# Will this change to a Trainium2 kernel pass its check?

The kernel runs 3 model parts in a row (gpt2xl, stablelm, starcoder3) on the 8 cores of one Trainium2 chip. It is written with Tile and Bass and kept as a source tree under src/, which a build step joins into one file. The check builds it, runs it in the instruction-level simulator with the race detector on, and compares the outputs with a reference. The source before the change passes.

## The change

~~~diff
--- a/src/common/consts.py
+++ b/src/common/consts.py
@@ -14,8 +14,7 @@
     g.memset(m.minus_half, -0.5)
     g.memset(m.V[:, :, :, 64:65], 1.0)
     for t in m.KTr:
-        m.nc.scalar.copy(t[64:65, :, :].rearrange("p s t -> p (s t)").rearrange("p (n e) -> p n e", e=128),
-                         m.ones[64:65, :].unsqueeze(1).to_broadcast([1, 12, 128]))
+        m.nc.vector.memset(t[64:65, :, :], 1.0)
 def rows(queue, stage, vector, at, n):
     full = n // 128
     queue.dma_start(stage[at:at + full, :], vector[0:full * 128].rearrange("(r c) -> r c", c=128))
--- a/src/common/exchange.py
+++ b/src/common/exchange.py
@@ -1,10 +1,24 @@
+from concourse import mybir
+from concourse.replica_groups import get_cc_xor_peer_info
 CHIP = [list(range(8))]
-def opened(m, outs, sems=1):
-    return m.tc.collective(replica_groups=CHIP, sems=sems, shared_outs=outs)
+def opened(m, outs, sems=1, to_one=False):
+    return m.tc.collective(replica_groups=CHIP, sems=sems, shared_outs=outs, alternate_barrier_sems=to_one)
 def gather(m, cc, slot, out, src, pattern, **sizes):
     inc = cc.remote_dma_broadcast_einops(out, src, remote_sem=cc.sems[slot], repeat=pattern, sizes=sizes)
     cc.wait_inc(cc.sems[slot], inc, acquire=[out])
 def scatter(m, cc, slot, out, src, pattern, **sizes):
     inc = cc.remote_dma_broadcast_einops(out, src, remote_sem=cc.sems[slot], rearrange=pattern, sizes=sizes)
     cc.wait_inc(cc.sems[slot], inc, acquire=[out])
+def to_rank0(m, cc, slot, out, dst, src):
+    peers = [get_cc_xor_peer_info(rank, rank) for rank in range(8)]
+    total = sum(p.peer_dma_mask.bit_count() for p in peers[1:])
+    for arm in m.tc.SwitchCoreId([mybir.EngineType.Pool]):
+        rank = arm.logical % 8
+        if rank:
+            peer = get_cc_xor_peer_info(arm.logical, rank, node_id_4=arm.node_id_4)
+            cc.remote_dma(dst(rank), src, remote_sem=cc.sems[slot], pid=peer.peer_pid, routing_id=peer.peer_routing_id,
+                          dma_engine_mask=peer.peer_dma_mask)
+        else:
+            cc.wait_entry_barrier(synchronizes=[out])
+            cc.wait_inc(cc.sems[slot], total, acquire=[out])
 
--- a/src/common/flip.py
+++ b/src/common/flip.py
@@ -18,11 +18,12 @@
                 o[1] = o[1] or mark
     s.last(m.pe, src, m.ident)
     return out
-def scaled(m, s, flipped, dst, gains, biases, *free):
-    first, marks = flipped[0][2], {}
+def scaled(m, s, flipped, dst, gains, biases, *free, first=None):
+    first, marks = first or m.dve, {}
+    other = m.act if first is m.dve else m.dve
     for k, (ps, mark, bank) in enumerate(flipped):
         r, out = ps.shape[0], dst(k)
-        line = m.dve if bank is first else m.act
+        line = first if bank is flipped[0][2] else other
         line.wait(mark, *free)
         if line is m.dve:
             inst = m.nc.vector.tensor_scalar(out, ps, gains(k, r), biases(k, r), ALU.mult, ALU.add)
--- a/src/common/stream.py
+++ b/src/common/stream.py
@@ -5,14 +5,14 @@
         self.m, self.n = m, 0
         self.slots = [Line(m, f"load{i}", None, step=16) for i in range(RING)]
         m.lines += self.slots
-    def load(self, s, dst, parts, *after, reads=()):
-        slot = self.slots[self.n % RING]
+    def load(self, s, dst, parts, *after, reads=(), by=None):
+        slot, line = self.slots[self.n % RING], by or self.m.sp
         self.n += 1
         if slot.n:
-            self.m.sp.wait((slot, slot.n, slot.part))
-        self.m.sp.wait(*after)
+            line.wait(slot.mark())
+        line.wait(*after)
         for to, src in parts:
-            mark = slot.tick(self.m.nc.sync.dma_start(to, src))
+            mark = slot.tick(line.e.dma_start(to, src))
         s.last(slot, dst, *reads)
         return mark
 def tiled(dst, src):
--- a/src/common/tables.py
+++ b/src/common/tables.py
@@ -11,6 +11,7 @@
     m.minus_half = p("minus_half", "K", 1792, [128, 1], F32)
     m.stage2 = p("stage2", "K", 4032, [80, 128])
     m.silu_free = [(), ()]
-    for name, shape in (("y0all", [768, 1600]), ("y1all", [256, 2048]), ("y2all", [24, 3072])):
-        setattr(m, name, m.nc.dram_tensor(name, shape, BF16)[:, :])
+    m.y0all = [m.nc.dram_tensor(f"y0all{h}", [8, 48, 1600], BF16)[:, :, :] for h in range(2)]
+    m.y1all = m.nc.dram_tensor("y1all", [8, 32, 2048], BF16)[:, :, :]
+    m.y2all = m.nc.dram_tensor("y2all", [24, 3072], BF16)[:, :]
 
--- a/src/gpt2xl/exchanges.py
+++ b/src/gpt2xl/exchanges.py
@@ -13,8 +13,14 @@
 def scatter_part(m, b):
     with exchange.opened(m, [m.recv[b]]) as cc:
         exchange.scatter(m, cc, 0, m.recv[b], m.part[b], "R (S a) n -> S (R a) n")
-def gather_y0(m, half):
+def send_y0(m, half):
     lo, hi = c.HALVES[half]
-    with exchange.opened(m, [m.y0all]) as cc:
-        exchange.gather(m, cc, 0, m.y0all[384 * half:384 * half + 384, :], m.y0[lo:hi, :], "R (i a) n -> S (i R a) n", i=3)
+    with exchange.opened(m, [m.y0all[half]], to_one=True) as cc:
+        exchange.to_rank0(m, cc, 0, m.y0all[half], lambda rank: m.y0all[half][rank, :, :], m.y0[lo:hi, :])
+    m.nc.sync.dma_start(m.y0all[half][0, :, :], m.y0[lo:hi, :])
+def store_y0(m, half):
+    for i in range(3):
+        at = 384 * half + 128 * i
+        m.nc.sync.dma_start(m.outs[0][at:at + 128, :].rearrange("(r a) n -> r a n", r=8), m.y0all[half][:, 16 * i:16 * i + 16, :],
+                            cond=m.pid == 0)
 
--- a/src/gpt2xl/front.py
+++ b/src/gpt2xl/front.py
@@ -2,26 +2,27 @@
 from src.common.lines import section
 from src.gpt2xl import config as c
 from src.gpt2xl import loads, norm1, qkv, vectors
-ORDER = "C0 C1 T0 C2 V0 T1 C3 V1 T2 C4 V2 Q00 T3 C5 Q01 T4 K00 V3 K01 T5 V4 Q10 V5 Q11 K10 K11".split()
+ORDER = "C0 C1 T0 C2 V0 T1 V1 C3 T2 V2 Q00 C4 T3 Q01 C5 T4 K00 V3 K01 T5 V4 Q10 V5 Q11 K10 K11".split()
 def run(m):
     with section(m, "front") as s:
         x = [loads.x(m, s, b) for b in range(3)]
         m.pid = m.nc.sync.partition_id()
         w = {"V": loads.heads(m, s, m.wv, "w_v")}
+        x.append(loads.x(m, s, 3))
+        w["Q"] = loads.heads(m, s, m.wq, "w_q")
+        x.append(loads.x(m, s, 4))
         stage, bv = vectors.of_heads(m, s)
-        w["Q"] = loads.heads(m, s, m.wq, "w_q")
-        centred, turned, x_free, xhat_free, used, cols = {}, {}, {}, {}, 0, None
+        centred, turned, xhat_free, used, cols = {}, {}, {}, 0, None
         for step in ORDER:
             b = int(step[1])
             if step[0] == "C":
-                if b > 2:
-                    x.append(loads.x(m, s, b, *x_free[b - 3]))
-                centred[b], x_free[b] = norm1.centre(m, s, b, x[b], (xhat_free.get(b - 2),))
+                centred[b] = norm1.centre(m, s, b, x[b], xhat_free.get(b - 3))
                 if b == 0:
                     w["K"] = loads.heads(m, s, m.wk, "w_k")
+                    x.append(loads.x(m, s, 5))
                 if b == 5:
                     vectors.rest(m, s)
-                    loads.big(m, s)
+                    loads.big(m, s, centred[5])
                 continue
             if step[0] == "T":
                 turned[b], xhat_free[b] = norm1.turn(m, s, b, centred[b])
--- a/src/gpt2xl/loads.py
+++ b/src/gpt2xl/loads.py
@@ -1,14 +1,15 @@
 from concourse import bass
 from src.common.stream import tiled
 from src.gpt2xl import config as c
-def x(m, s, b, *after):
-    return m.stream.load(s, m.xt[b % 3], [(m.xt[b % 3], m.ins["gpt2xl_x"][128 * b:128 * b + 128, :])], *after)
+def x(m, s, b):
+    return m.stream.load(s, m.xt[b], [(m.xt[b], m.ins["gpt2xl_x"][128 * b:128 * b + 128, :])])
 def heads(m, s, dst, name):
     w = m.ins["gpt2xl_" + name]
     return m.stream.load(s, dst, tiled(dst[:, :, 0:192], w[:, bass.ds(m.pid * 192, 192)]) + tiled(dst[:, :, 192:256], w[:, 1536:1600]))
-def big(m, s):
-    for dst, name in ((m.wo, "w_o"), (m.wup, "w_up"), (m.wdn, "w_down")):
+def big(m, s, *x_read):
+    for dst, name in ((m.wup, "w_up"), (m.wdn, "w_down")):
         m.stream.load(s, dst, tiled(dst, m.ins["gpt2xl_" + name]))
+    m.stream.load(s, m.wo, tiled(m.wo, m.ins["gpt2xl_w_o"]), *x_read)
 def owned(m, s):
     parts = []
     for b in range(c.BLOCKS):
--- a/src/gpt2xl/norm1.py
+++ b/src/gpt2xl/norm1.py
@@ -1,20 +1,17 @@
 from src.common import flip, norm
 from src.gpt2xl import config as c
 def centre(m, s, b, loaded, xhat_free):
-    x, mv, st = m.xt[b % 3], m.mv[b % 2], m.st[b % 2]
-    mark = norm.stats(m, s, x, c.CHUNKS, st, mv, (loaded, *xhat_free))
-    s.last(m.dve, x)
-    mark2 = norm.scales(m, s, mv, c.EPS, mark)
-    mark3 = norm.centred(m, s, m.act, m.xhat[b % 2], x, mv, loaded, mark2, *xhat_free)
-    return mark3, (mark, mark3)
+    x, mv, st = m.xt[b], m.mv[b % 2], m.st[b % 2]
+    mark = norm.scales(m, s, mv, c.EPS, norm.stats(m, s, x, c.CHUNKS, st, mv, (loaded,)))
+    return norm.centred(m, s, m.dve, m.xhat[b % 3], x, mv, mark, xhat_free)
 def columns(m, gain, bias):
     return [lambda k, r, at=at: m.cols1[0:r, at + k:at + k + 1] for at in (gain, bias)]
 def turn(m, s, b, mark):
     banks = [m.bank[2 * (b % 2)], m.bank[2 * (b % 2) + 1]]
     tiles = [(128 * k, c.krows(k)) for k in range(c.KT)]
-    ps = flip.transposes(m, s, m.xhat[b % 2], tiles, banks, 8, mark)
+    ps = flip.transposes(m, s, m.xhat[b % 3], tiles, banks, 8, mark)
     gains, biases = columns(m, 0, 13)
     at = 128 * (b % 3)
     dst = lambda k: m.hT[b // 3][0:c.krows(k), k, at:at + 128]
-    return flip.scaled(m, s, ps, dst, gains, biases), ps[-1][1]
+    return flip.scaled(m, s, ps, dst, gains, biases, first=m.act), ps[-1][1]
 
--- a/src/gpt2xl/plan.py
+++ b/src/gpt2xl/plan.py
@@ -6,8 +6,8 @@
     m.h2T = [p(f"h2T{h}", "D", h * 9984, [128, 8, c.KT, 48]) for h in range(2)]
     m.recv = [p(f"recv{b}", "D", b * 3200, [128, c.D]) for b in range(c.BLOCKS)]
     m.wq, m.wk, m.wv = (p(f"w{n}", "E", 6656 * i, [128, c.KT, 256]) for i, n in enumerate("qkv"))
-    m.xt = [p(f"xt{i}", "F", 3072 + 3200 * i, [128, c.D]) for i in range(3)]
-    m.xhat = [p(f"xhat{i}", "F", 12672 + 3200 * i, [128, c.D]) for i in range(2)]
+    m.xt = [p(f"xt{b}", "A", 3200 * b, [128, c.D]) for b in range(c.BLOCKS)]
+    m.xhat = [p(f"centred{i}", "F", 3072 + 3200 * i, [128, c.D]) for i in range(3)]
     m.PT = [p(f"PT{i}", "F", 7680 + 4608 * i, [128, 6, c.HALF]) for i in range(2)]
     m.mix = [p(f"mix{h}", "F", 16896 + 1536 * h, [128, 3, 256]) for h in range(2)]
     m.mixown = p("mixown", "F", 0, [112, 8, 192])
--- a/src/gpt2xl/vectors.py
+++ b/src/gpt2xl/vectors.py
@@ -6,15 +6,15 @@
     m.nc.vector.memset(m.stage1c, 0.0)
     for n, name in enumerate(("g_a", "b_a")):
         rows(m.nc.scalar, m.stage1, m.ins["gpt2xl_" + name], 13 * n, c.D)
-def heads(m, name, v):
+def heads(m, name, v, pid):
     at = 2 * name
-    own = lambda lo, n: v[bass.ds(m.pid * 192 + lo, n)][None, :]
+    own = lambda lo, n: v[bass.ds(pid * 192 + lo, n)][None, :]
     return [(m.stage1b[at:at + 1, :], own(0, 128)), (m.stage1b[at + 1:at + 2, 0:64], own(128, 64)), (m.stage1b[at + 1:at + 2, 64:128], v[1536:1600][None, :])]
 def of_heads(m, s):
-    i = m.ins
-    stage = m.stream.load(s, m.stage1b, heads(m, 0, i["gpt2xl_b_q"]) + heads(m, 1, i["gpt2xl_b_k"]))
+    i, pid = m.ins, m.nc.scalar.partition_id()
+    stage = m.stream.load(s, m.stage1b, heads(m, 0, i["gpt2xl_b_q"], pid) + heads(m, 1, i["gpt2xl_b_k"], pid), by=m.act)
     v = i["gpt2xl_b_v"]
-    bv = m.stream.load(s, m.bv, [(m.bv[:, 0:192], v[bass.ds(m.pid * 192, 192)][None, :]), (m.bv[:, 192:256], v[1536:1600][None, :])])
+    bv = m.stream.load(s, m.bv, [(m.bv[:, 0:192], v[bass.ds(pid * 192, 192)][None, :]), (m.bv[:, 192:256], v[1536:1600][None, :])], by=m.act)
     return stage, bv
 def rest(m, s):
     i, parts = m.ins, []
--- a/src/schedule.py
+++ b/src/schedule.py
@@ -77,7 +77,7 @@
         enter2.turn(m, s, centred[0], m.bank[4])
     enter2.gather(m)
     enter3.gather_residual(m)
-    exchanges.gather_y0(m, 0)
+    exchanges.send_y0(m, 0)
     block(m, 5, m.bank[5:8] + m.bank[0:1])
 def stablelm(m):
     with section(m, "hidden_a") as s:
@@ -90,12 +90,14 @@
                 m.stream.load(s, m.bo3, [(m.bo3, m.ins["starcoder3_b_o"][None, :])])
     with section(m, "finish_b") as s:
         finish.run(m, s, 1, m.bank[5:8], c1.CHUNKS)
-    exchanges.gather_y0(m, 1)
+    exchanges.send_y0(m, 1)
+    exchanges.store_y0(m, 0)
     with section(m, "hidden_b") as s:
         for f in range(4, c2.FT):
             hidden2.run(m, s, f, m.bank[1 + 2 * (f % 2):3 + 2 * (f % 2)])
         down2.pad(m, s)
     with section(m, "down2_0") as s:
+        weights(m, s, [(m.wo3, "starcoder3_w_o")])
         down2.run(m, s, 0, m.bank[4:8])
     enter3.gather_parts(m)
     with section(m, "down2_1") as s:
@@ -104,23 +106,24 @@
 def starcoder3(m):
     with section(m, "enter3") as s:
         mark = enter3.rows(m, s, m.bank[4:8])
-        weights(m, s, [(m.wo3, "starcoder3_w_o")], mark)
         ready = enter3.centre(m, s, mark)
         h3 = enter3.turn(m, s, ready, m.bank[0])
         project3.run(m, s, h3, m.bank[1])
     project3.scatter(m)
-    m.nc.sync.dma_start(m.outs[0], m.y0all, max_dma_last_dim=1600)
     with section(m, "finish2") as s:
         down2.finish(m, s, m.bank[2:6])
-    down2.output(m)
+    down2.send(m)
     with section(m, "attend3") as s:
         ready = rotary3.run(m, s, m.bank[0])
         past, new = m.bank[1:3], m.bank[3]
         views, marks = scores3.raw(m, s, ready, past, new)
         mark = scores3.minus_max(m, s, views, marks, new, past, m.bank[0])
         marks = scores3.exponentials(m, s, views, mark, new, past)
+        m.sp.wait(marks[0])
         values3.run(m, s, marks, m.bank[4], m.bank[5])
     values3.gather(m)
+    exchanges.store_y0(m, 1)
+    down2.store(m)
     with section(m, "output3") as s:
         output3.run(m, s, m.bank[6])
     output3.send(m)
--- a/src/stablelm/down.py
+++ b/src/stablelm/down.py
@@ -27,8 +27,12 @@
             mark = m.dve.tick(m.nc.vector.tensor_tensor(m.y1[:, a + cut:a + size], ps[:, cut:size], m.y0[0:32, 0:size - cut], ALU.add))
         bank.freed = (mark,)
         s.last(m.dve, bank.f32, m.y1, m.y0)
-def output(m):
-    with exchange.opened(m, [m.y1all]) as cc:
-        exchange.gather(m, cc, 0, m.y1all, m.y1, "R (j a) n -> S (j R a) n", j=2)
-    m.nc.sync.dma_start(m.outs[1], m.y1all[0:192, :])
+def send(m):
+    with exchange.opened(m, [m.y1all], to_one=True) as cc:
+        exchange.to_rank0(m, cc, 0, m.y1all, lambda rank: m.y1all[rank, :, :], m.y1)
+    m.nc.sync.dma_start(m.y1all[0, :, :], m.y1)
+def store(m):
+    for j, owners in ((0, 8), (1, 4)):
+        m.nc.sync.dma_start(m.outs[1][128 * j:128 * j + 16 * owners, :].rearrange("(r a) n -> r a n", a=16),
+                            m.y1all[0:owners, 16 * j:16 * j + 16, :], cond=m.pid == 0)
 
~~~

## Review

The diff moves xt into pool "A" at 3200*b for six blocks, and xhat to "F" 3072 onward. Which tiles does any file of src/ place in pools "A" and "F", at which offsets and shapes?

~~~text
$ grep -rnE 'p\(f?"[^"]+", "[AF]"|"[AF]",|def p\b|p = |POOL' src
src/starcoder3/plan.py:4:    p = m.arena.place
src/starcoder3/plan.py:5:    m.KT3 = p("KT3", "A", 24576, [128, c.PAIRS, c.NJ, 128])
src/starcoder3/plan.py:40:    m.b3 = p("b3", "F", 17792, [1, 448])
src/starcoder3/rotary.py:22:    tp = bank.bf16
src/common/lines.py:4:        self.name, self.e, self.sem, self.step = name, engine, m.tc.alloc_semaphore("line_" + name), step
src/common/lines.py:46:    m.pe, m.act, m.dve, m.pool, m.sp = (
src/common/tables.py:3:    p = m.arena.place
src/gpt2xl/plan.py:4:    p = m.arena.place
src/gpt2xl/plan.py:9:    m.xt = [p(f"xt{i}", "F", 3072 + 3200 * i, [128, c.D]) for i in range(3)]
src/gpt2xl/plan.py:10:    m.xhat = [p(f"xhat{i}", "F", 12672 + 3200 * i, [128, c.D]) for i in range(2)]
src/gpt2xl/plan.py:11:    m.PT = [p(f"PT{i}", "F", 7680 + 4608 * i, [128, 6, c.HALF]) for i in range(2)]
src/gpt2xl/plan.py:12:    m.mix = [p(f"mix{h}", "F", 16896 + 1536 * h, [128, 3, 256]) for h in range(2)]
src/gpt2xl/plan.py:13:    m.mixown = p("mixown", "F", 0, [112, 8, 192])
src/gpt2xl/plan.py:14:    m.mix24 = p("mix24", "F", 3072, [112, 8, 64])
src/gpt2xl/plan.py:15:    m.mixT = p("mixT", "F", 4096, [128, c.KT, 112])
src/gpt2xl/plan.py:16:    m.xhat2 = p("xhat2", "F", 7680, [112, c.D])
src/gpt2xl/plan.py:17:    m.h2own = [p(f"h2own{h}", "F", 10880 + 1248 * h, [128, c.KT, 48]) for h in range(2)]
src/gpt2xl/plan.py:18:    m.part = [p(f"part{b}", "F", 3200 * b, [128, c.D]) for b in range(c.BLOCKS)]
src/gpt2xl/plan.py:25:    m.wo = p("wo", "A", 0, [128, c.KT, c.D])
src/gpt2xl/plan.py:26:    m.wup = p("wup", "B", 0, [128, c.KT, c.FF])
src/stablelm/plan.py:4:    p = m.arena.place
src/stablelm/plan.py:7:    m.wd2 = p("wd2", "A", 0, [128, c.FT, c.D])
src/stablelm/plan.py:8:    m.xhatl = p("xhatl", "F", 4096, [32, c.D])
src/stablelm/plan.py:9:    m.h1own = [p(f"h1own{j}", "F", 8192 + 512 * j, [128, c.KT, 16]) for j in range(2)]
src/stablelm/plan.py:11:    m.gained = p("gained", "F", 0, [128, 2, 256], F32)
src/stablelm/plan.py:15:    m.recv2 = [p(f"recv2{j}", "F", 9600 + 4096 * j, [128, c.D]) for j in range(2)]
src/stablelm/enter.py:29:        tmp = m.gained[:, j, :].rearrange("p (k a) -> p k a", k=16)
src/stablelm/hidden.py:11:    tmp = m.silu[f % 2][0:r, :]
~~~

The six xt fill A 0 to 19200 in the changed plan, under wo at A 0 (plan.py line 25), with wd2 at A 0 and KT3 at A 24576. The schedule hunks start at line 77: what runs before and around send_y0, store_y0 and the w_o load?

~~~text
$ cat -n src/schedule.py | sed -n '50,129p'
50	        rowd = loads.bias_down(m, s)
51	        mark = project.multiply(m, s, project.turned(m, s, m.bank[0:2]), m.bank[2:6])
52	        ready = norm2.run(m, s, mark, m.bank[6:8] + m.bank[0:2])
53	        norm2.with_bias(m, s, (rowd,), ready)
54	    exchanges.gather_h2(m)
55	    with section(m, "keys") as s:
56	        keys3.turn(m, s, m.bank[2:6])
57	    with section(m, "up0") as s:
58	        up.run(m, s, 0, m.bank[0:4], lambda mark: (weights(m, s, [(m.wd2, "stablelm_w_down")], mark), keys3.load(m, s, m.V3, "v_past")))
59	    with section(m, "up1") as s:
60	        up.run(m, s, 1, m.bank[0:4])
61	def block(m, b, banks, before=None):
62	    with section(m, f"down{b}") as s:
63	        if before:
64	            before(s)
65	        down.run(m, s, b, banks)
66	    exchanges.scatter_part(m, b)
67	def gpt2xl_down(m):
68	    low, high = m.bank[0:4], m.bank[4:8]
69	    for b in range(4):
70	        block(m, b, (high, low)[b % 2])
71	    centred = {}
72	    def sums(s):
73	        mark = finish.run(m, s, 0, high, c2.STATS, enter2.statistics(m, s))
74	        centred[0] = enter2.centre(m, s, mark)
75	    block(m, 4, low, sums)
76	    with section(m, "turn2") as s:
77	        enter2.turn(m, s, centred[0], m.bank[4])
78	    enter2.gather(m)
79	    enter3.gather_residual(m)
80	    exchanges.gather_y0(m, 0)
81	    block(m, 5, m.bank[5:8] + m.bank[0:1])
82	def stablelm(m):
83	    with section(m, "hidden_a") as s:
84	        for f in range(4):
85	            hidden2.run(m, s, f, m.bank[1 + 2 * (f % 2):3 + 2 * (f % 2)])
86	            if not f:
87	                after = m.pe.mark()
88	                weights(m, s, [(m.w3[:, :, 0:384], "starcoder3_w_q"), (m.w3[:, :, 384:416], "starcoder3_w_k"), (m.w3[:, :, 416:448], "starcoder3_w_v")], after)
89	                m.stream.load(s, m.b3, [(m.b3[:, a:a + n], m.ins["starcoder3_" + name][None, :]) for a, name, n in ((0, "b_q", 384), (384, "b_k", 32), (416, "b_v", 32))])
90	                m.stream.load(s, m.bo3, [(m.bo3, m.ins["starcoder3_b_o"][None, :])])
91	    with section(m, "finish_b") as s:
92	        finish.run(m, s, 1, m.bank[5:8], c1.CHUNKS)
93	    exchanges.gather_y0(m, 1)
94	    with section(m, "hidden_b") as s:
95	        for f in range(4, c2.FT):
96	            hidden2.run(m, s, f, m.bank[1 + 2 * (f % 2):3 + 2 * (f % 2)])
97	        down2.pad(m, s)
98	    with section(m, "down2_0") as s:
99	        down2.run(m, s, 0, m.bank[4:8])
100	    enter3.gather_parts(m)
101	    with section(m, "down2_1") as s:
102	        down2.run(m, s, 1, m.bank[0:4])
103	    down2.scatter(m)
104	def starcoder3(m):
105	    with section(m, "enter3") as s:
106	        mark = enter3.rows(m, s, m.bank[4:8])
107	        weights(m, s, [(m.wo3, "starcoder3_w_o")], mark)
108	        ready = enter3.centre(m, s, mark)
109	        h3 = enter3.turn(m, s, ready, m.bank[0])
110	        project3.run(m, s, h3, m.bank[1])
111	    project3.scatter(m)
112	    m.nc.sync.dma_start(m.outs[0], m.y0all, max_dma_last_dim=1600)
113	    with section(m, "finish2") as s:
114	        down2.finish(m, s, m.bank[2:6])
115	    down2.output(m)
116	    with section(m, "attend3") as s:
117	        ready = rotary3.run(m, s, m.bank[0])
118	        past, new = m.bank[1:3], m.bank[3]
119	        views, marks = scores3.raw(m, s, ready, past, new)
120	        mark = scores3.minus_max(m, s, views, marks, new, past, m.bank[0])
121	        marks = scores3.exponentials(m, s, views, mark, new, past)
122	        values3.run(m, s, marks, m.bank[4], m.bank[5])
123	    values3.gather(m)
124	    with section(m, "output3") as s:
125	        output3.run(m, s, m.bank[6])
126	    output3.send(m)
127	def run(m):
128	    prologue(m)
129	    gpt2xl_attention(m)
~~~

Line 107 loads wo3 after mark of enter3.rows; the change loads it in down2_0 (line 98) with no mark. weights is a helper in this file. Where is wo3 placed and used in src/, and which tiles share its pool?

~~~text
$ grep -rnE '\bwo3\b|p\(f?"[^"]*", "[BCDEK]"|p\(f"w\{n\}|def weights|def place|\bpad\b' src
src/starcoder3/output.py:12:    pairs = [(m.mixc[:, h, :], m.wo3[:, h, :]) for h in range(24)] + [(m.ones[0:1, 0:24], m.bo3)]
src/starcoder3/plan.py:3:def place(m):
src/starcoder3/plan.py:6:    m.Kn = p("Kn", "E", 0, [128, c.PAIRS, c.NJ, 128])
src/starcoder3/plan.py:7:    m.V3 = p("V3", "E", 0, [128, c.PAIRS, c.NJ, 128])
src/starcoder3/plan.py:8:    m.y0odd = p("y0odd", "B", 16896, [64, 1600])
src/starcoder3/plan.py:9:    m.w3 = p("w3", "B", 20800, [128, c.KT, 448])
src/starcoder3/plan.py:10:    m.wo3 = p("wo3", "C", 0, [128, c.KT, 384])
src/starcoder3/plan.py:11:    m.p16 = p("p16", "D", 0, [128, 2048])
src/starcoder3/plan.py:12:    m.p8 = p("p8", "D", 4096, [64, 2048])
src/starcoder3/plan.py:13:    m.x3 = p("x3", "D", 8192, [24, c.D])
src/starcoder3/plan.py:14:    m.xhat3 = p("xhat3", "D", 14336, [24, 2048])
src/starcoder3/plan.py:15:    m.y3 = p("y3", "D", 0, [24, 384])
src/starcoder3/plan.py:16:    m.x3own = p("x3own", "D", 1024, [24, 384])
src/starcoder3/plan.py:17:    m.mixc = p("mixc", "D", 18432, [128, 24, 24])
src/starcoder3/plan.py:19:    m.q3 = p("q3", "B", 0, [24, 448], F32)
src/starcoder3/plan.py:20:    m.q72 = p("q72", "B", 1792, [72, 128], F32)
src/starcoder3/plan.py:21:    m.kn = p("kn", "B", 2304, [3, 256], F32)
src/starcoder3/plan.py:22:    m.vn = p("vn", "B", 3328, [3, 256], F32)
src/starcoder3/plan.py:23:    m.vnb = p("vnb", "B", 4352, [3, 256])
src/starcoder3/plan.py:24:    m.turn = [p(f"turn{i}", "B", 4864 + 512 * i, [72, 128], F32) for i in range(2)]
src/starcoder3/plan.py:25:    m.turn += [p(f"turn{i}", "D", i * 1024, [3, 256], F32) for i in (2, 3)]
src/starcoder3/plan.py:26:    m.qr = p("qr", "B", 5888, [72, 128])
src/starcoder3/plan.py:27:    m.kr = p("kr", "B", 6144, [3, 256])
src/starcoder3/plan.py:28:    m.qT3 = p("qT3", "B", 6656, [128, 72])
src/starcoder3/plan.py:29:    m.kT3 = p("kT3", "B", 6816, [128, 2, 3])
src/starcoder3/plan.py:30:    m.mx3 = [p(f"mx3{i}", "B", 6848 + 160 * i, [128, 72]) for i in range(3)]
src/starcoder3/plan.py:31:    m.snb = p("snb", "B", 7328, [3, 72])
src/starcoder3/plan.py:32:    m.diag = p("diag", "B", 7488, [72, 72])
src/starcoder3/plan.py:33:    m.neg72 = p("neg72", "B", 7648, [72, 1], F32)
src/starcoder3/plan.py:34:    m.bo3 = p("bo3", "B", 7680, [1, 384])
src/starcoder3/plan.py:41:    m.gained3 = p("gained3", "D", 4096, [128, c.KT, 24], F32)
src/starcoder3/plan.py:42:    m.mv3 = p("mv3", "K", 2272, [24, 4], F32)
src/starcoder3/plan.py:43:    m.cosb = p("cosb", "K", 3040, [72, 64])
src/starcoder3/plan.py:44:    m.sinb = p("sinb", "K", 3168, [72, 64])
src/starcoder3/plan.py:45:    m.ss = p("ss", "K", 3296, [72, 2, 64], F32)
src/starcoder3/plan.py:46:    m.st3 = p("st3", "K", 1952, [24, 6, 6], F32)
src/starcoder3/plan.py:47:    m.pick8 = p("pick8", "K", 3808, [64, 24])
src/starcoder3/plan.py:48:    m.mask3 = p("mask3", "K", 3872, [3, 2, 3, 12])
src/schedule.py:18:def weights(m, s, names, *after):
src/schedule.py:97:        down2.pad(m, s)
(78 lines in all)
~~~

The schedule listing showed block at lines 61 to 66 closing with scatter_part, and the diff queues store_y0 before hidden_b. How do Line marks, section and last order a tile's later user?

~~~text
$ cat -n src/common/lines.py | sed -n '1,80p'
1	from contextlib import contextmanager
2	class Line:
3	    def __init__(self, m, name, engine, step=1):
4	        self.name, self.e, self.sem, self.step = name, engine, m.tc.alloc_semaphore("line_" + name), step
5	        self.n, self.seen, self.part = 0, {}, None
6	    def tick(self, inst):
7	        inst.then_inc(self.sem, self.step)
8	        self.n += self.step
9	        return self, self.n, self.part
10	    def wait(self, *marks):
11	        for mark in marks:
12	            if mark is None or mark[2] != self.part or self.seen.get(mark[0].name, 0) >= mark[1]:
13	                continue
14	            self.seen[mark[0].name] = mark[1]
15	            self.e.wait_ge(mark[0].sem, mark[1])
16	    def mark(self):
17	        return self, self.n, self.part
18	    def settle(self):
19	        self.wait(self.mark())
20	class Section:
21	    def __init__(self, m, serial):
22	        self.m, self.ends, self.serial = m, {}, serial
23	    def last(self, line, *tensors):
24	        for t in tensors:
25	            name = t.tensor.name
26	            self.ends.setdefault(name, [self.m.arena.whole[name], {}])[1][line.name] = (line, line.n)
27	    def fill(self, done):
28	        for t, by in self.ends.values():
29	            for line, n in by.values():
30	                done.setdefault((line.sem, n), []).append(t)
31	        for line in self.m.lines:
32	            if line.n:
33	                done.setdefault((line.sem, line.n), [])
34	@contextmanager
35	def section(m, name):
36	    done, s = {}, Section(m, m.sections)
37	    m.sections += 1
38	    for line in m.lines:
39	        line.n, line.seen, line.part = 0, {}, s.serial
40	    with m.tc.tile_critical(name=name, done=done):
41	        yield s
42	        s.fill(done)
43	def make(m):
44	    nc = m.nc
45	    m.sections = 0
46	    m.pe, m.act, m.dve, m.pool, m.sp = (
47	        Line(m, n, e) for n, e in (("pe", nc.tensor), ("act", nc.scalar), ("dve", nc.vector), ("pool", nc.gpsimd), ("sp", nc.sync)))
48	    m.lines = [m.pe, m.act, m.dve, m.pool, m.sp]
~~~

lines.py lines 10 to 15 drop a mark of another section or one already waited for. wo3 lies at C 0. Which gpt2xl and stablelm tiles lie in C and the other pools?

~~~text
$ grep -rnE 'p\(f?"[^"]*", "[BCDE]"|weights\(|"w\{n\}|RING|arena|opened\(' src
src/main.py:4:from src.common.arena import Arena
src/main.py:20:    m = SimpleNamespace(tc=tc, nc=nc, outs=[o[:, :] for o in outs], arena=Arena(nc), pid=None)
src/main.py:22:    m.bank = m.arena.bank
src/starcoder3/output.py:18:    with exchange.opened(m, [m.y2all]) as cc:
src/starcoder3/values.py:26:    with exchange.opened(m, [m.mixall]) as cc:
src/starcoder3/project.py:9:    with exchange.opened(m, [m.q72, m.kn, m.vn], sems=3) as cc:
src/starcoder3/plan.py:1:from src.common.arena import F32
src/starcoder3/plan.py:4:    p = m.arena.place
src/starcoder3/plan.py:6:    m.Kn = p("Kn", "E", 0, [128, c.PAIRS, c.NJ, 128])
src/starcoder3/plan.py:7:    m.V3 = p("V3", "E", 0, [128, c.PAIRS, c.NJ, 128])
src/starcoder3/plan.py:8:    m.y0odd = p("y0odd", "B", 16896, [64, 1600])
src/starcoder3/plan.py:9:    m.w3 = p("w3", "B", 20800, [128, c.KT, 448])
src/starcoder3/plan.py:10:    m.wo3 = p("wo3", "C", 0, [128, c.KT, 384])
src/starcoder3/plan.py:11:    m.p16 = p("p16", "D", 0, [128, 2048])
src/starcoder3/plan.py:12:    m.p8 = p("p8", "D", 4096, [64, 2048])
src/starcoder3/plan.py:13:    m.x3 = p("x3", "D", 8192, [24, c.D])
src/starcoder3/plan.py:14:    m.xhat3 = p("xhat3", "D", 14336, [24, 2048])
src/starcoder3/plan.py:15:    m.y3 = p("y3", "D", 0, [24, 384])
src/starcoder3/plan.py:16:    m.x3own = p("x3own", "D", 1024, [24, 384])
src/starcoder3/plan.py:17:    m.mixc = p("mixc", "D", 18432, [128, 24, 24])
src/starcoder3/plan.py:19:    m.q3 = p("q3", "B", 0, [24, 448], F32)
src/starcoder3/plan.py:20:    m.q72 = p("q72", "B", 1792, [72, 128], F32)
src/starcoder3/plan.py:21:    m.kn = p("kn", "B", 2304, [3, 256], F32)
src/starcoder3/plan.py:22:    m.vn = p("vn", "B", 3328, [3, 256], F32)
src/starcoder3/plan.py:23:    m.vnb = p("vnb", "B", 4352, [3, 256])
src/starcoder3/plan.py:24:    m.turn = [p(f"turn{i}", "B", 4864 + 512 * i, [72, 128], F32) for i in range(2)]
src/starcoder3/plan.py:25:    m.turn += [p(f"turn{i}", "D", i * 1024, [3, 256], F32) for i in (2, 3)]
src/starcoder3/plan.py:26:    m.qr = p("qr", "B", 5888, [72, 128])
src/starcoder3/plan.py:27:    m.kr = p("kr", "B", 6144, [3, 256])
src/starcoder3/plan.py:28:    m.qT3 = p("qT3", "B", 6656, [128, 72])
src/starcoder3/plan.py:29:    m.kT3 = p("kT3", "B", 6816, [128, 2, 3])
src/starcoder3/plan.py:30:    m.mx3 = [p(f"mx3{i}", "B", 6848 + 160 * i, [128, 72]) for i in range(3)]
src/starcoder3/plan.py:31:    m.snb = p("snb", "B", 7328, [3, 72])
src/starcoder3/plan.py:32:    m.diag = p("diag", "B", 7488, [72, 72])
src/starcoder3/plan.py:33:    m.neg72 = p("neg72", "B", 7648, [72, 1], F32)
src/starcoder3/plan.py:34:    m.bo3 = p("bo3", "B", 7680, [1, 384])
src/starcoder3/plan.py:41:    m.gained3 = p("gained3", "D", 4096, [128, c.KT, 24], F32)
src/starcoder3/enter.py:6:    with exchange.opened(m, [m.p16, m.p8], sems=2) as cc:
src/starcoder3/enter.py:10:    with exchange.opened(m, [m.y0odd]) as cc:
src/schedule.py:18:def weights(m, s, names, *after):
(76 lines in all)
~~~

Besides the pools, to_rank0 calls wait_entry_barrier and wait_inc in rank 0's arm alone; ranks 1 to 7 only call remote_dma there. Where in the library are alternate_barrier_sems, wait_entry_barrier and the barrier semaphores of collective defined and used?

~~~text
$ grep -rnE 'alternate_barrier_sems|wait_entry_barrier|entry_barrier|def collective|def remote_dma\b|def wait_inc' lib/concourse
(library or docs, not printed)
~~~

The greps pointed to tile.py in the library: line 619 and 763 for the alternate barrier, 1200 to 1214 for wait_entry_barrier. They did not list every C tile. What must a collective with a rank that sends without a wait_inc satisfy, and what may reuse its semaphores?

~~~text
$ cat -n lib/concourse/tile.py | sed -n '596,675p'
(library or docs, not printed)
~~~

Another hazard is the sp.wait added to attend3. Where does tile.py define tile_critical, and when are a section's semaphores cleared relative to waits on every engine?

~~~text
$ grep -rnE 'def tile_critical|done=|sem_clear|clear.*semaphore|semaphores?.*(clear|reset|zero)|critical.*(wait|clear|sem|barrier)' lib/concourse/tile.py
(library or docs, not printed)
~~~

Those lines showed no clearing rule for a section's done counts. A page on Tile may state it. Where do docs/ say what a critical section requires of semaphore waits, done and the reset of its semaphores at the end?

~~~text
$ grep -rnE 'tile_critical|critical section' docs
(library or docs, not printed)
~~~

The docs grep pointed to 02-tile.md lines 118 to 140 for critical sections. Still open from the diff: sp.wait(marks[0]) as the last sp act of attend3, and wo3 started in down2_0. How are entry waits and counts of a done section handled?

~~~text
$ cat -n docs/trainium-docs/programming-models/02-tile.md | sed -n '112,186p'
(library or docs, not printed)
~~~

Lines 118 and 151 to 157: counts of listed semaphores accumulate until the context closes, so the tail wait of sp keeps its count, while accesses inside one body get no order from Tile. Which tiles lie in C beside wo3, who names y0all or y1all, and which DMAs use cond?

~~~text
$ grep -rnE '"C"|y[01]all|cond=|matmul\(|SwitchCoreId|m\.wdn|m\.wd2|def weights|RING =' src
src/starcoder3/values.py:17:            nc.tensor.matmul(out[:, cols], m.V3[:, a, j, :], m.P3[:, j, cols], start=j == 0, stop=False)
src/starcoder3/values.py:19:        inst = nc.tensor.matmul(out[:, cols], m.vnb[:, g:g + 128], m.pnew[:, cols], start=False, stop=True)
src/starcoder3/plan.py:10:    m.wo3 = p("wo3", "C", 0, [128, c.KT, 384])
src/starcoder3/scores.py:11:        nc.tensor.matmul(new.f32[0:3, 36 * g:36 * g + 36], m.kT3[:, g, :], m.qT3[:, 36 * g:36 * g + 36], start=not g, stop=False,
src/starcoder3/scores.py:13:    marks.append(m.pe.tick(nc.tensor.matmul(new.f32[0:3, 0:72], m.ident[0:3, 0:3], m.mask3.rearrange("p g t h -> p (g t h)"),
src/starcoder3/scores.py:20:                inst = nc.tensor.matmul(view[:, j, 12 * a:12 * a + 12], m.KT3[:, a, 7 * i + j, :], m.qT3[:, 12 * a:12 * a + 12],
src/starcoder3/scores.py:50:        m.act.wait(m.pe.tick(nc.tensor.matmul(views[i], m.ones[0:72, :], m.diag.unsqueeze(1).to_broadcast([72, n, 72]),
src/starcoder3/scores.py:55:    m.act.wait(m.pe.tick(nc.tensor.matmul(ps, m.ones[0:72, 0:3], m.diag, start=False, stop=True, skip_group_check=True)))
src/schedule.py:18:def weights(m, s, names, *after):
src/schedule.py:58:        up.run(m, s, 0, m.bank[0:4], lambda mark: (weights(m, s, [(m.wd2, "stablelm_w_down")], mark), keys3.load(m, s, m.V3, "v_past")))
src/schedule.py:112:    m.nc.sync.dma_start(m.outs[0], m.y0all, max_dma_last_dim=1600)
src/common/gemm.py:5:        inst = m.nc.tensor.matmul(out, lhsT, rhs, start=k == 0, stop=k == n - 1)
src/common/stream.py:2:RING = 8
src/common/tables.py:14:    for name, shape in (("y0all", [768, 1600]), ("y1all", [256, 2048]), ("y2all", [24, 3072])):
src/gpt2xl/down.py:8:        pairs = [(m.hid[b // 3][0:c.frows(f), f, at:at + 128], m.wdn[0:c.frows(f), f, a:a + size]) for f in range(c.FT)]
src/gpt2xl/front.py:16:            if step[0] == "C":
src/gpt2xl/exchanges.py:18:    with exchange.opened(m, [m.y0all]) as cc:
src/gpt2xl/exchanges.py:19:        exchange.gather(m, cc, 0, m.y0all[384 * half:384 * half + 384, :], m.y0[lo:hi, :], "R (i a) n -> S (i R a) n", i=3)
src/gpt2xl/plan.py:27:    m.wdn = p("wdn", "B", 20800, [128, c.FT, c.D])
src/gpt2xl/scores.py:20:        inst = nc.tensor.matmul(bank.f32[:, 0:n], m.QT[half][0:64, slot, 128 * i:128 * i + 128], m.KTr[kh][0:64, slot, 0:n], start=True, stop=not last)
src/gpt2xl/scores.py:22:            inst = nc.tensor.matmul(bank.f32[:, n - 128:n], m.ident, m.mask_qk, start=False, stop=True)
src/gpt2xl/scores.py:56:        inst = nc.tensor.matmul(bank.f32[:, lo:c.HALF], m.KTr[j // 3][:, slot, 128 * (j % 3):128 * (j % 3) + 128],
src/gpt2xl/scores.py:59:            inst = nc.tensor.matmul(bank.f32[:, lo:lo + 128], m.ident, m.mask_kq, start=False, stop=True)
src/gpt2xl/scores.py:73:            inst = nc.tensor.matmul(ps[:, i, :], PT[:, j, 128 * i:128 * i + 128], m.V[:, j, slot, :], start=j == 0, stop=j == b)
src/gpt2xl/loads.py:10:    for dst, name in ((m.wo, "w_o"), (m.wup, "w_up"), (m.wdn, "w_down")):
src/gpt2xl/qkv.py:11:        inst = nc.tensor.matmul(ps, w[0:r, k, 128 * mt:128 * mt + 128], m.hT[half][0:r, k, :], start=k == 0, stop=k == c.KT - 1)
src/gpt2xl/qkv.py:29:        nc.tensor.matmul(ps, m.hT[b // 3][0:r, k, 128 * (b % 3):128 * (b % 3) + 128], m.wv[0:r, k, :], start=k == 0, stop=False)
src/gpt2xl/qkv.py:30:    mark = m.pe.tick(nc.tensor.matmul(ps, m.ones[0:1, :], m.bv, start=False, stop=True))
src/stablelm/down.py:9:        pairs = [(m.hid2[0:c.frows(f), f, 128 * j:128 * j + n], m.wd2[0:c.frows(f), f, a:a + size]) for f in range(c.FT)]
src/stablelm/down.py:31:    with exchange.opened(m, [m.y1all]) as cc:
src/stablelm/down.py:32:        exchange.gather(m, cc, 0, m.y1all, m.y1, "R (j a) n -> S (j R a) n", j=2)
src/stablelm/down.py:33:    m.nc.sync.dma_start(m.outs[1], m.y1all[0:192, :])
src/stablelm/plan.py:5:    m.wg = p("wg", "C", 0, [128, c.KT, c.FF])
src/stablelm/plan.py:6:    m.wu = p("wu", "C", 22528, [128, c.KT, c.FF])
src/stablelm/plan.py:7:    m.wd2 = p("wd2", "A", 0, [128, c.FT, c.D])
~~~

C holds wg, wu and wo3; down.py line 9 reads hid2 and wd2, and "C" shows no hid2. cond and SwitchCoreId appear in no listed source line, so rank-0 stores stay open. wo follows centred[5] over xt: which engines read xt and mv in stats, scales and centred, and who waits for the load?

~~~text
$ cat -n src/common/norm.py | sed -n '1,60p'
1	from concourse import mybir
2	ALU = mybir.AluOpType
3	ACT = mybir.ActivationFunctionType
4	def stats(m, s, src, chunks, st, mv, ready, again=0):
5	    nc, n = m.nc, len(chunks)
6	    m.dve.wait(*ready)
7	    for i, (a, size) in enumerate(chunks):
8	        mark = m.dve.tick(nc.vector.bn_stats(st[:, i, :], src[:, a:a + size]))
9	    return aggregate(m, s, st, mv, n, mark, again)
10	def aggregate(m, s, st, mv, n, mark, again=0):
11	    nc = m.nc
12	    m.dve.wait(mark)
13	    if again:
14	        m.dve.wait(m.dve.tick(nc.vector.tensor_copy(st[:, n:n + again, :], st[:, 0:again, :])))
15	    mark = m.dve.tick(nc.vector.bn_aggr(mv[:, 0:2], st[:, 0:n + again, :]))
16	    s.last(m.dve, st, mv)
17	    return mark
18	def scales(m, s, mv, eps, mark):
19	    g, n = m.nc.gpsimd, mv.shape[0]
20	    m.pool.wait(mark)
21	    m.pool.wait(m.pool.tick(g.tensor_scalar(mv[:, 1:2], mv[:, 1:2], eps, None, ALU.add)))
22	    m.pool.wait(m.pool.tick(g.tensor_tensor(mv[:, 2:3], mv[:, 1:2], m.minus_half[0:n, :], ALU.pow)))
23	    mark = m.pool.tick(g.tensor_scalar(mv[:, 3:4], mv[:, 0:1], mv[:, 2:3], -1.0, ALU.mult, ALU.mult))
24	    s.last(m.pool, mv, m.minus_half)
25	    return mark
26	def centred(m, s, line, out, src, mv, *ready):
27	    line.wait(*ready)
28	    if line is m.act:
29	        inst = m.nc.scalar.activation(out, src, ACT.Identity, bias=mv[:, 3:4], scale=mv[:, 2:3])
30	    else:
31	        inst = m.nc.vector.tensor_scalar(out, src, mv[:, 0:1], mv[:, 2:3], ALU.subtract, ALU.mult)
32	    mark = line.tick(inst)
33	    s.last(line, out, src, mv)
34	    return mark
~~~

norm.py closes the xt question: bn_stats and the non-ACT centred branch read x on DVE, centred waits for the Pool mark and records x, out and mv. Still open: rank-0-only stores with cond, the arm counts of to_rank0, and hidden2's record of wg. What does the check of the changed kernel report?

## Verdict

1. xt moves to A 0-19200 (6 x 3200), under wo at A 0. The old wo load had no wait on x. Now sp waits for centred[5]: norm.py lines 6-8 and 27-33 put both reads of x on DVE, in block order, so the overwrite is ordered. Closed.
2. mv and st alternate by b % 2. scales runs on Pool (lines 18-25); DVE waits for its mark before centred, and the next bn_aggr is behind that on DVE. xhat has three buffers and waits for turn b-3. Closed.
3. wo3 (C 0) shares bytes with wg (C 0). The old load waited for mark in enter3; the new one opens down2_0, whose products read hid2 and wd2 (down.py line 9). By 02-tile.md line 154, for a section with done=, tensors that alloc_sbuf_tensor_at put on shared bytes under different names, and whose SBTensorHandle the code did not build itself, are ordered at a body's edges as if they overlapped; if the arena places tiles so, hidden_b's reads of wg likely come first; hidden2 itself was not read.
4. sp.wait(marks[0]) ends sp's work in attend3. Counts of listed semaphores accumulate, so a late wait is likely still met. The form of marks[0] was not read.
5. to_rank0 drops the receive wait on ranks 1-7. alternate_barrier_sems is set, and rank 0 waits for entry and announces the arrivals with wait_inc. The arm counts were not read: open, likely sound.
6. Rank-0-only stores weigh most. Row maps agree with the old patterns, but cond and the cores that the check compares were not read: open, likely accepted.

Forecast: passes.

## The check

~~~text
tile_stack_gpt2xl_stablelm_starcoder3.py: 41 modules, 1347 lines
Relative error of output 0 in the simulator: 3.959e-03
Relative error of output 1 in the simulator: 5.572e-03
Relative error of output 2 in the simulator: 6.180e-03
1 passed
~~~

## What the pass rests on

The changed kernel passes with errors from 3.959e-03 to 6.180e-03. The wo load over xt is an overwrite inside a body with an explicit mark. loads.big follows vectors.rest in front.py: does rest put any wait on sp that would order the wo load behind centred[5] by itself?

~~~text
$ cat -n src/gpt2xl/vectors.py | sed -n '1,50p'
1	from concourse import bass
2	from src.common.consts import rows
3	from src.gpt2xl import config as c
4	def first(m):
5	    m.nc.vector.memset(m.stage1, 0.0)
6	    m.nc.vector.memset(m.stage1c, 0.0)
7	    for n, name in enumerate(("g_a", "b_a")):
8	        rows(m.nc.scalar, m.stage1, m.ins["gpt2xl_" + name], 13 * n, c.D)
9	def heads(m, name, v, pid):
10	    at = 2 * name
11	    own = lambda lo, n: v[bass.ds(pid * 192 + lo, n)][None, :]
12	    return [(m.stage1b[at:at + 1, :], own(0, 128)), (m.stage1b[at + 1:at + 2, 0:64], own(128, 64)), (m.stage1b[at + 1:at + 2, 64:128], v[1536:1600][None, :])]
13	def of_heads(m, s):
14	    i, pid = m.ins, m.nc.scalar.partition_id()
15	    stage = m.stream.load(s, m.stage1b, heads(m, 0, i["gpt2xl_b_q"], pid) + heads(m, 1, i["gpt2xl_b_k"], pid), by=m.act)
16	    v = i["gpt2xl_b_v"]
17	    bv = m.stream.load(s, m.bv, [(m.bv[:, 0:192], v[bass.ds(pid * 192, 192)][None, :]), (m.bv[:, 192:256], v[1536:1600][None, :])], by=m.act)
18	    return stage, bv
19	def rest(m, s):
20	    i, parts = m.ins, []
21	    for name, at, n in (("g_m", 0, c.D), ("b_m", 13, c.D), ("b_up", 26, c.FF)):
22	        parts += row_parts(m.stage1c, i["gpt2xl_" + name], at, n)
23	    m.stream.load(s, m.stage1c, parts)
24	    parts = []
25	    for name, at, n in (("stablelm_g_m", 0, 2048), ("stablelm_b_m", 16, 2048), ("starcoder3_g_a", 32, 3072), ("starcoder3_b_a", 56, 3072)):
26	        parts += row_parts(m.stage2, i[name], at, n)
27	    m.stream.load(s, m.stage2, parts)
28	    for dst, name in ((m.cosb, "cos"), (m.sinb, "sin")):
29	        m.stream.load(s, dst, [(dst, i["starcoder3_" + name][0:1, :].to_broadcast([72, 64]))])
30	def row_parts(stage, v, at, n):
31	    full = n // 128
32	    parts = [(stage[at:at + full, :], v[0:full * 128].rearrange("(r c) -> r c", c=128))]
33	    if n % 128:
34	        parts.append((stage[at + full:at + full + 1, 0:n % 128], v[full * 128:n][None, :]))
35	    return parts
~~~

The other side of that overwrite is the load itself: loads.big takes x_read and hands it to the stream for wo after w_up and w_down. Which lines carry the mark, and what else does sp wait for ahead of wo?

~~~text
$ cat -n src/gpt2xl/loads.py | sed -n '1,40p'
1	from concourse import bass
2	from src.common.stream import tiled
3	from src.gpt2xl import config as c
4	def x(m, s, b):
5	    return m.stream.load(s, m.xt[b], [(m.xt[b], m.ins["gpt2xl_x"][128 * b:128 * b + 128, :])])
6	def heads(m, s, dst, name):
7	    w = m.ins["gpt2xl_" + name]
8	    return m.stream.load(s, dst, tiled(dst[:, :, 0:192], w[:, bass.ds(m.pid * 192, 192)]) + tiled(dst[:, :, 192:256], w[:, 1536:1600]))
9	def big(m, s, *x_read):
10	    for dst, name in ((m.wup, "w_up"), (m.wdn, "w_down")):
11	        m.stream.load(s, dst, tiled(dst, m.ins["gpt2xl_" + name]))
12	    m.stream.load(s, m.wo, tiled(m.wo, m.ins["gpt2xl_w_o"]), *x_read)
13	def owned(m, s):
14	    parts = []
15	    for b in range(c.BLOCKS):
16	        lo = 16 * (b % 3) + 64 * (b // 3)
17	        parts.append((m.xown[lo:lo + 16, :], m.ins["gpt2xl_x"][bass.ds(m.pid * 16 + 128 * b, 16), :]))
18	    return m.stream.load(s, m.xown, parts), m.stream.load(s, m.rowb, [(m.rowb, m.ins["gpt2xl_b_o"][None, :].partition_broadcast(112))])
19	def bias_down(m, s):
20	    return m.stream.load(s, m.rowd, [(m.rowd, m.ins["gpt2xl_b_down"][None, :].partition_broadcast(112))])
~~~

The caller in front.py gives centred[5] to loads.big at step C5. Which instructions of sp and DVE stand around that call in the changed order, and does any of them order sp behind the centring of block 5?

~~~text
$ cat -n src/gpt2xl/front.py | sed -n '1,55p'
1	from src.common import consts
2	from src.common.lines import section
3	from src.gpt2xl import config as c
4	from src.gpt2xl import loads, norm1, qkv, vectors
5	ORDER = "C0 C1 T0 C2 V0 T1 V1 C3 T2 V2 Q00 C4 T3 Q01 C5 T4 K00 V3 K01 T5 V4 Q10 V5 Q11 K10 K11".split()
6	def run(m):
7	    with section(m, "front") as s:
8	        x = [loads.x(m, s, b) for b in range(3)]
9	        m.pid = m.nc.sync.partition_id()
10	        w = {"V": loads.heads(m, s, m.wv, "w_v")}
11	        x.append(loads.x(m, s, 3))
12	        w["Q"] = loads.heads(m, s, m.wq, "w_q")
13	        x.append(loads.x(m, s, 4))
14	        stage, bv = vectors.of_heads(m, s)
15	        centred, turned, xhat_free, used, cols = {}, {}, {}, 0, None
16	        for step in ORDER:
17	            b = int(step[1])
18	            if step[0] == "C":
19	                centred[b] = norm1.centre(m, s, b, x[b], xhat_free.get(b - 3))
20	                if b == 0:
21	                    w["K"] = loads.heads(m, s, m.wk, "w_k")
22	                    x.append(loads.x(m, s, 5))
23	                if b == 5:
24	                    vectors.rest(m, s)
25	                    loads.big(m, s, centred[5])
26	                continue
27	            if step[0] == "T":
28	                turned[b], xhat_free[b] = norm1.turn(m, s, b, centred[b])
29	                continue
30	            bank, used = m.bank[4 + used % 4], used + 1
31	            if step[0] == "V":
32	                qkv.values(m, s, b, bank, w["V"], bv, *turned[b])
33	                continue
34	            cols = cols or consts.turned(m, s, m.stage1b, m.cols1, 26, 4, bank, stage)
35	            ready = [mark for i in range(3) for mark in turned[3 * b + i]]
36	            wt, dst, bias = (m.wq, m.QT, 26) if step[0] == "Q" else (m.wk, m.KTr, 28)
37	            qkv.heads(m, s, wt, dst, bias, b, int(step[2]), bank, w[step[0]], cols, *ready)
~~~

The printed lines showed one such order, the mark centred[5] from front.py line 25: vectors.rest passes no marks, and loads.big passes one only for wo. Counted from x(0), wo is load 17 and reuses the slot of load 9, w_k. Does the check fail once that mark is gone?

The mark centred[5] at src/gpt2xl/front.py line 25 guards the six xt buffers, A 0 to 19200, against the wo load at A 0 in the same body, where Tile adds no order. Without it the marks that the printed lines make sp wait for ahead of wo are those of slots; the slot of wo waits for w_k, not for DVE. The DMA of wo can then write while DVE still has bn_stats or centred to run on xt, and also while x(5) may be arriving. The kernel should fail with a race on those bytes.

~~~diff
--- a/src/gpt2xl/front.py
+++ b/src/gpt2xl/front.py
@@ -22,7 +22,7 @@
                     x.append(loads.x(m, s, 5))
                 if b == 5:
                     vectors.rest(m, s)
-                    loads.big(m, s, centred[5])
+                    loads.big(m, s)
                 continue
             if step[0] == "T":
                 turned[b], xhat_free[b] = norm1.turn(m, s, b, centred[b])
~~~

The check should fail with a data race: likely RaceCondition between the DMA into wo and a DVE read of an xt buffer.

~~~text
tile_stack_gpt2xl_stablelm_starcoder3.py: 41 modules, 1347 lines
E   concourse.bass_interp.WorkerRaceCondition: Worker process crashed during simulation: 1 (exit code 1), 2 (exit code 1), 3 (exit code 1), 4 (exit code 1), 5 (exit code 1), 6 (exit code 1), 7 (exit code 1), 8 (exit code 1)
E   Worker 1 raised bass_rust.RaceCondition: Single-core race (core 0)
E   WRITE(timed_kernel/wo_150) without proper synchronization with prior op READ(timed_kernel/xt0_116) which is DVE instruction #15, but this WRITE is only synchronized with DVE instructions through #2. The current op is SDMA packets on HWDGE queue of SP (qSPDynamicHW) engines 0,1,2,3,4,5,6,7,8,9,10,11,12,13,14,15 (#34 on engine 0).
E   Prior Instruction I-313 : DVE TensorScalarPtr wait:S[DVE_88]>=8 out=[dt.bfloat16@timed_kernel/centred0_122_set:[[1600, 128], [1, 1600]]] in=[dt.bfloat16@timed_kernel/xt0_116_set:[[1600, 128], [1, 1600]], dt.float32@timed_kernel/mv0_161_set:[[4, 128], [1, 1]], dt.float32@timed_kernel/mv0_161_set+2:[[4, 128], [1, 1]]] op0=AluOpType.subtract reverse0=False op1=AluOpType.mult reverse1=False apply_transpose=False is_tensor_scalar_addr=False is_scalar_tensor_tensor=False is_tensor_tensor_scan=False negate_second_output=False  update:S[line_dve]++1 layer=timed_kernel
E   Current Instruction I-638 :  SP DMACopy wait:S[line_load1]>=80 out=[dt.bfloat16@timed_kernel/wo_150_set:[[20800, 128], [1600, 12], [1, 1600]]] in=[dt.bfloat16@gpt2xl_w_o_set:[[1600, 128], [204800, 12], [1, 1600]]] queue=qSPDynamicHW mode=Copy oob_is_err=True cce_op=AluOpType.bypass single_packet=False ant_dge_precooked=True  update:S[line_load1]+=16 layer=timed_kernel
E   Prior READ AP: PhysicalAccessPattern(ap=[[1600, 128], [1, 1600]], offset=0, dtype=dt.bfloat16, dynamic_ap_info=None, memref='timed_kernel/xt0_116', memsetref='timed_kernel/xt0_116_set', shape_register=None, bass_ap=None)
E   Current WRITE AP: PhysicalAccessPattern(ap=[[20800, 128], [1600, 12], [1, 1600]], offset=0, dtype=dt.bfloat16, dynamic_ap_info=None, memref='timed_kernel/wo_150', memsetref='timed_kernel/wo_150_set', shape_register=None, bass_ap=None)
E   Shadow view of prior READ:9
E   Shadow view of current WRITE:445
E   Prior Instruction Traceback:
E     File "test_sim_stack_gpt2xl_stablelm_starcoder3.py", line 1161, in test_tile_stack_gpt2xl_stablelm_starcoder3
E       _rtest()
E     File "test_sim_stack_gpt2xl_stablelm_starcoder3.py", line 867, in test_tile_stack_gpt2xl_stablelm_starcoder3
E       _ret = tile_stack_gpt2xl_stablelm_starcoder3_kernel(tc, ins, outs)
E     File "src/main.py:30, in tile_stack_gpt2xl_stablelm_starcoder3_kernel
E       schedule__run(m)
E     File "src/schedule.py:132, in schedule__run
E       schedule__gpt2xl_attention(m)
E     File "src/schedule.py:30, in schedule__gpt2xl_attention
E       gpt2xl_front__run(m)
E     File "src/gpt2xl/front.py:19, in gpt2xl_front__run
E       centred[b] = gpt2xl_norm1__centre(m, s, b, x[b], xhat_free.get(b - 3))
E     File "src/gpt2xl/norm1.py:6, in gpt2xl_norm1__centre
E       return common_norm__centred(m, s, m.dve, m.xhat[b % 3], x, mv, mark, xhat_free)
E     File "src/common/norm.py:31, in common_norm__centred
E       inst = m.nc.vector.tensor_scalar(out, src, mv[:, 0:1], mv[:, 2:3], common_norm__ALU.subtract, common_norm__ALU.mult)
E   Current Instruction Traceback:
E     File "test_sim_stack_gpt2xl_stablelm_starcoder3.py", line 1161, in test_tile_stack_gpt2xl_stablelm_starcoder3
E       _rtest()
E     File "test_sim_stack_gpt2xl_stablelm_starcoder3.py", line 867, in test_tile_stack_gpt2xl_stablelm_starcoder3
E       _ret = tile_stack_gpt2xl_stablelm_starcoder3_kernel(tc, ins, outs)
E     File "src/main.py:30, in tile_stack_gpt2xl_stablelm_starcoder3_kernel
E       schedule__run(m)
E     File "src/schedule.py:132, in schedule__run
E       schedule__gpt2xl_attention(m)
E     File "src/schedule.py:30, in schedule__gpt2xl_attention
E       gpt2xl_front__run(m)
E     File "src/gpt2xl/front.py:25, in gpt2xl_front__run
E       gpt2xl_loads__big(m, s)
E     File "src/gpt2xl/loads.py:12, in gpt2xl_loads__big
...
E     File "src/common/stream.py:15, in load
E       mark = slot.tick(line.e.dma_start(to, src))
E   caused by RuntimeError: in instruction I-638: OpDebugInfo(OpDebugInfoData { op_name: None, tensorizer_id: None, filename: Some("tile_stack_gpt2xl_stablelm_starcoder3.py"), lineno: Some(104), bass_funcname: Some("common_stream__Stream.load"), kernel_name: Some("test_tile_stack_gpt2xl_stablelm_starcoder3:timed_kernel"), 
E   (The other workers' errors are in this exception's `raised`, and on stderr.)
1 failed
~~~

## Why

In the changed kernel the six xt tiles lie at A 0 to 19200, under wo at A 0, and both are used in the body of the section front. front.py line 25 hands centred[5] to loads.big, so sp waits for that DVE mark before loading wo; norm1.py and norm.py put the bn_stats and centring reads of xt on DVE. The changed kernel passed. With that mark removed, the check raised RaceCondition: the wo write against DVE's read of xt0, instruction #15, with order only through DVE #2. The runs do not isolate the change's other parts, such as to_rank0, the rank-0 stores or the earlier wo3 load.

In front, loads over xt held when sp waited for marks behind the reads of the old bytes, x before the change and wo after it; wo without its mark raced.

Read before the verdict: src/schedule.py:50-129, src/common/lines.py:1-80, lib/concourse/tile.py:596-675, docs/trainium-docs/programming-models/02-tile.md:112-186, src/common/norm.py:1-60.
